# Will this change to a Trainium2 kernel pass its check?

The kernel runs 3 model parts in a row (electra, cnx2, lstm) on the 8 cores of one Trainium2 chip. It is written with Tile and Bass and kept as a source tree under src/, which a build step joins into one file. The check builds it, runs it in the instruction-level simulator with the race detector on, and compares the outputs with a reference. The source before the change passes.

## The change

~~~diff
--- a/src/cnx2/down.py
+++ b/src/cnx2/down.py
@@ -1,24 +1,33 @@
 from src.common.matmul import group
+from src.common.section import section
 from src.common.types import ACT, ALU, CORES, F32, P
 from src.cnx2.config import CT, FM, HALO, OWN, T
 from src.cnx2.plan import COLS
 def run(k, b, port, loads):
     nc, w, hid, ys = k.nc, k.sb(f"c{b}_wdown"), k.sb(f"c{b}_hid"), k.sb(f"c{b}_ys")
     lo = HALO if b == 0 else 0
-    for t in range(CT):
-        ps = k.ps(t, [P, T], F32, "down")
-        group(k, ps[:, :], [(w[:, m, t * P : (t + 1) * P], hid[:, m, :]) for m in range(FM)])
-        if t == 0:
-            loads(k.stream.gate())
-        out, in_, ls = ys[:, :, t, lo : lo + OWN], ps[:].rearrange("p (s c) -> p s c", c=OWN), COLS[b].col(k, "ls", t)
-        if t % 2:
-            nc.scalar.activation(out, in_, ACT.Copy, scale=ls)
-        else:
-            nc.vector.tensor_scalar_mul(out, in_, ls)
-    if lo:
-        hi = lo + OWN
-        nc.vector.tensor_copy(ys[:, 1:, :, :lo], ys[:, :-1, :, hi - lo : hi])
-        nc.vector.tensor_copy(ys[:, :-1, :, hi:], ys[:, 1:, :, lo : 2 * lo])
+    banks = [k.ps(t, [P, T], F32, "down") for t in range(CT)]
+    with section(k, f"down{b}") as s:
+        for t, ps in enumerate(banks):
+            last = group(k, ps[:, :], [(w[:, m, t * P : (t + 1) * P], hid[:, m, :]) for m in range(FM)])
+            out, in_, ls = ys[:, :, t, lo : lo + OWN], ps[:].rearrange("p (s c) -> p s c", c=OWN), COLS[b].col(k, "ls", t)
+            full = s.done(last, "pe")
+            if t % 2:
+                s.wait(nc.scalar, "pe", full)
+                s.done(nc.scalar.activation(out, in_, ACT.Copy, scale=ls), "act")
+            else:
+                s.wait(nc.vector, "pe", full)
+                s.done(nc.vector.tensor_scalar_mul(out, in_, ls), "dve")
+        if lo:
+            hi = lo + OWN
+            s.wait(nc.vector, "act", CT // 2)
+            s.wait(nc.vector, "dve", CT // 2)
+            s.done(nc.vector.tensor_copy(ys[:, 1:, :, :lo], ys[:, :-1, :, hi - lo : hi]), "dve")
+            s.done(nc.vector.tensor_copy(ys[:, :-1, :, hi:], ys[:, 1:, :, lo : 2 * lo]), "dve")
+        s.finished("pe", w, hid)
+        s.finished("act", *banks[1::2], ys)
+        s.finished("dve", *banks[::2], COLS[b].tile(k), ys)
+    loads(k.stream.gate())
     port.scatter(ys[:].rearrange("p s t c -> p s (t c)"), "R p S c -> S p R c")
 def prepare(k):
     ys = k.sb("c0_ys")
--- a/src/cnx2/output.py
+++ b/src/cnx2/output.py
@@ -1,18 +1,10 @@
-from src.common.clear import clear as clear_slots
-from src.common.matmul import copy
 from src.common.types import BF16, P
-from src.cnx2.config import CT, D, OWN
-def rows(k):
-    ps = k.ps(7, [P, D], BF16, "y1")
+from src.cnx2.config import CT, D, T
+TILES = T // P
+def rows(k, i):
+    x, y, ps = k.sb("l_xT"), k.sb(f"c_y{i % 2}"), k.ps(6 + i % 2, [P, D], BF16, "y1")
     for t in range(CT):
-        k.nc.tensor.transpose(ps[:OWN, t * P : (t + 1) * P], k.sb("c_yT")[:, t, :], k.sb("ident")[:, :])
-    copy(k, k.sb("c_y")[:, 0, :], ps[:OWN, :], act=True)
-def clear(k):
-    clear_slots(k, k.sb("c_y")[:, 1:, :])
-def piece(k, i, n):
-    y, rows = k.sb("c_y"), slice(i * OWN // n, (i + 1) * OWN // n)
-    return (y[rows], lambda r: y[rows, r, :]), y[rows, 0, :]
-def store(k):
-    y = k.sb("c_y")
-    k.nc.sync.dma_start(out=k.outs[1][:, :].rearrange("(r p) n -> p r n", p=OWN), in_=y[:])
+        k.nc.tensor.transpose(ps[:, t * P : (t + 1) * P], x[:, t, i * P : (i + 1) * P], k.sb("ident")[:, :])
+    k.nc.scalar.copy(y[:], ps[:])
+    k.nc.sync.dma_start(out=k.outs[1][i * P : (i + 1) * P, :], in_=y[:])
 
--- a/src/cnx2/plan.py
+++ b/src/cnx2/plan.py
@@ -35,7 +35,7 @@
 SPANS = [
     Span("c_mask", (P, WIDE), F32, "begin", "c0_sum"),
     Span("c_yT", (P, CT, OWN), BF16, "c1_sum", "l_recur"),
-    Span("c_y", (OWN, CORES, D), BF16, "begin", "l_recur"),
+    *[Span(f"c_y{i}", (P, D), BF16, "l_recur", "l_recur") for i in range(2)],
     *block_spans(0),
     *block_spans(1),
 ]
--- a/src/cnx2/up.py
+++ b/src/cnx2/up.py
@@ -1,16 +1,25 @@
 from src.common.matmul import group
+from src.common.section import section
 from src.common.types import ACT, ALU, F32, P
 from src.cnx2.config import CT, FM, T
 from src.cnx2.plan import COLS
 def run(k, b, loads):
-    w, h, hid, g = k.sb(f"c{b}_wup"), k.sb(f"c{b}_hTa"), k.sb(f"c{b}_hid"), k.sb(f"c{b}_grn")
-    for m in range(FM):
-        ps = k.ps(3 + m, [P, T], F32, "up")
-        group(k, ps[:, :], [(w[:, t, m * P : (m + 1) * P], h[:, :, t, :]) for t in range(CT)])
-        if m == 0:
-            loads(k.stream.gate())
-        k.nc.scalar.activation(hid[:, m, :], ps[:, :], ACT.Gelu_apprx_tanh, bias=COLS[b].col(k, "b_up", m))
-        k.nc.vector.scalar_tensor_tensor(
-            k.sb(f"c{b}_sq")[:], hid[:, m, :], 1.0, hid[:, m, :], ALU.mult, ALU.mult, accum_out=g[:, 0, m : m + 1]
-        )
+    nc, w, h, hid, g, sq = k.nc, *(k.sb(f"c{b}_{x}") for x in ("wup", "hTa", "hid", "grn", "sq"))
+    banks = [k.ps(3 + m, [P, T], F32, "up") for m in range(FM)]
+    with section(k, f"up{b}") as s:
+        for m, ps in enumerate(banks):
+            last = group(k, ps[:, :], [(w[:, t, m * P : (m + 1) * P], h[:, :, t, :]) for t in range(CT)])
+            s.wait(nc.scalar, "pe", s.done(last, "pe"))
+            gelu = nc.scalar.activation(hid[:, m, :], ps[:, :], ACT.Gelu_apprx_tanh, bias=COLS[b].col(k, "b_up", m))
+            s.wait(nc.vector, "act", s.done(gelu, "act"))
+            if m:
+                s.wait(nc.vector, "dve", m)
+            square = nc.vector.scalar_tensor_tensor(
+                sq[:], hid[:, m, :], 1.0, hid[:, m, :], ALU.mult, ALU.mult, accum_out=g[:, 0, m : m + 1]
+            )
+            s.done(square, "dve")
+        s.finished("pe", w, h)
+        s.finished("act", *banks, COLS[b].tile(k))
+        s.finished("dve", hid, sq, g)
+    loads(k.stream.gate())
 
--- a/src/common/kernel.py
+++ b/src/common/kernel.py
@@ -7,7 +7,7 @@
         self.arena = Arena(tc, stack, spans)
         self.stream = Stream(self)
         self.exchange = Exchange(self)
-        self._pid = None
+        self._pid, self.flags = None, {}
     @property
     def pid(self):
         if self._pid is None:
--- a/src/common/matmul.py
+++ b/src/common/matmul.py
@@ -2,15 +2,13 @@
 def group(k, out, pairs, start=True, stop=True):
     pairs = list(pairs)
     for i, (lhsT, rhs) in enumerate(pairs):
-        k.nc.tensor.matmul(out, lhsT, rhs, start=start and i == 0, stop=stop and i == len(pairs) - 1)
+        last = k.nc.tensor.matmul(out, lhsT, rhs, start=start and i == 0, stop=stop and i == len(pairs) - 1)
+    return last
 def turned(k, out, blocks):
     for i, b in enumerate(blocks):
         k.nc.tensor.matmul(out[:, i, :], b, k.sb("ident")[:, :], start=True, stop=True)
 def copy(k, out, in_, act):
-    if act:
-        k.nc.scalar.copy(out, in_)
-    else:
-        k.nc.vector.tensor_copy(out, in_)
+    return k.nc.scalar.copy(out, in_) if act else k.nc.vector.tensor_copy(out, in_)
 def scale_shift(k, out, in_, scale, shift, act):
     if act:
         k.nc.scalar.activation(out, in_, ACT.Identity, bias=shift, scale=scale)
--- a/src/common/params.py
+++ b/src/common/params.py
@@ -21,6 +21,8 @@
         raw, cols = k.sb(f"{self.name}_raw"), k.sb(f"{self.name}_cols")
         k.nc.tensor.transpose(ps[:, :], raw[:, :], k.sb("ident")[: self.rows, : self.rows])
         k.nc.vector.tensor_copy(cols[:, :], ps[:, :])
+    def tile(self, k):
+        return k.sb(f"{self.name}_cols")
     def col(self, k, key, i=0):
         c = self.first[key] + i
         return k.sb(f"{self.name}_cols")[:, c : c + 1]
--- /dev/null
+++ b/src/common/section.py
@@ -0,0 +1,37 @@
+from contextlib import contextmanager
+class Flag:
+    def __init__(self, k, name):
+        self.sem, self.count = k.tc.alloc_semaphore(name), 0
+    def raise_by(self, inst):
+        inst.then_inc(self.sem, 1)
+        self.count += 1
+        return self.count
+class Section:
+    def __init__(self, k, name):
+        self.k, self.name, self.flags, self.tiles, self.seen = k, name, {}, {}, {}
+    def flag(self, name):
+        if name not in self.flags:
+            pool = self.k.flags
+            if name not in pool:
+                pool[name] = Flag(self.k, f"flag_{name}")
+            pool[name].count = 0
+            self.flags[name], self.tiles[name] = pool[name], []
+        return self.flags[name]
+    def done(self, inst, flag):
+        return self.flag(flag).raise_by(inst)
+    def wait(self, engine, flag, count):
+        key = (id(engine), flag)
+        if count > self.seen.get(key, 0):
+            self.seen[key] = count
+            engine.wait_ge(self.flag(flag).sem, count)
+    def finished(self, flag, *tiles):
+        self.flag(flag)
+        self.tiles[flag] += [t[:] for t in tiles]
+@contextmanager
+def section(k, name):
+    s, done = Section(k, name), {}
+    with k.tc.tile_critical(name=name, done=done):
+        yield s
+        for flag, tiles in s.tiles.items():
+            done[(s.flags[flag].sem, s.flags[flag].count)] = tiles
+
--- a/src/electra/ffn.py
+++ b/src/electra/ffn.py
@@ -1,29 +1,39 @@
 from src.common.matmul import group
+from src.common.section import section
 from src.common.types import ACT, F32, P
 from src.electra.config import D, FT, KT, NR
 from src.electra.plan import COLS, PIECES
 from src.electra.proj import Sums, norm_transposed
 LEAD = 3
+BANKS = 4
 PER = FT // PIECES
-def up(k, m):
-    x, w, at = k.sb("e_x1T"), k.sb(f"e_wup{m // PER}"), (m % PER) * P
-    h = k.ps(2 + m % 4, [P, NR], F32, "h")
-    group(k, h[:, :], [(w[:, c, at : at + P], x[:, c, :]) for c in range(KT)])
-    k.nc.scalar.activation(k.sb("e_hid")[:, m, :], h[:, :], ACT.Gelu_apprx_tanh, bias=COLS.col(k, "b_up", m))
-def ffn(k, loads):
-    x, y = k.sb("e_x1T"), Sums(k, (6, 7), "y")
-    for m in range(LEAD):
-        up(k, m)
-    y.add(k.sb("ones")[:1, :NR], k.sb("e_orow")[:, D:])
-    for c in range(KT):
-        y.add_block(x[:, c, :], k.sb("ident")[:, :], c * P)
-    for m in range(FT):
-        if m + LEAD < FT:
-            up(k, m + LEAD)
-        y.add(k.sb("e_hid")[:, m, :], k.sb(f"e_wdown{m // PER}")[:, m % PER, :], stop=m == FT - 1)
-        if m in loads:
-            loads[m](k.stream.gate())
+def up(k, s, h, m):
+    x, w, at, ps = k.sb("e_x1T"), k.sb(f"e_wup{m // PER}"), (m % PER) * P, h[m % BANKS]
+    s.wait(k.nc.tensor, "act", m - BANKS + 1)
+    last = group(k, ps[:, :], [(w[:, c, at : at + P], x[:, c, :]) for c in range(KT)])
+    s.wait(k.nc.scalar, "up", s.done(last, "up"))
+    gelu = k.nc.scalar.activation(k.sb("e_hid")[:, m, :], ps[:, :], ACT.Gelu_apprx_tanh, bias=COLS.col(k, "b_up", m))
+    s.done(gelu, "act")
+def ffn(k):
+    x, hid, row = k.sb("e_x1T"), k.sb("e_hid"), k.sb("e_orow")
+    y, h = Sums(k, (6, 7), "y"), [k.ps(2 + i, [P, NR], F32, "h") for i in range(BANKS)]
+    with section(k, "ffn") as s:
+        for m in range(LEAD):
+            up(k, s, h, m)
+        y.add(k.sb("ones")[:1, :NR], row[:, D:])
+        for c in range(KT):
+            y.add_block(x[:, c, :], k.sb("ident")[:, :], c * P)
+        for m in range(FT):
+            if m + LEAD < FT:
+                up(k, s, h, m + LEAD)
+            s.wait(k.nc.tensor, "act", m + 1)
+            last = y.add(hid[:, m, :], k.sb(f"e_wdown{m // PER}")[:, m % PER, :], stop=m == FT - 1)
+        s.done(last, "down")
+        weights = [k.sb(f"e_w{x}{q}") for x in ("up", "down") for q in range(PIECES)]
+        s.finished("down", *y.ps, x, row, hid, k.sb("ones"), k.sb("ident"), *weights)
+        s.finished("act", *h, COLS.tile(k))
+        s.finished("up")
     return y
 def finish(k, y):
-    norm_transposed(k, y, "g_m", "b_m", k.sb("e_yT"), (1, 2, 3), (10, 5))
+    norm_transposed(k, y, "g_m", "b_m", k.sb("e_yT"), (1, 2, 3), (8, 4))
 
--- a/src/electra/output.py
+++ b/src/electra/output.py
@@ -9,10 +9,10 @@
     copy(k, k.sb("e_y")[:NR, 0, :], ps[:NR, :], act=True)
 def clear(k):
     clear_slots(k, k.sb("e_y")[:, 1:, :])
-def piece(k, i, n):
-    y, end = k.sb("e_y"), HEAD + HALO + OWN
-    rows = slice(i * -(-end // n), min((i + 1) * -(-end // n), end))
-    return (y[rows], lambda r: y[rows, r, :]), y[rows, 0, :]
+def send(k, behind):
+    y, n = k.sb("e_y"), HEAD + HALO + OWN
+    with k.exchange.open_rank0([(y[:n], lambda r: y[:n, r, :])], behind=behind) as send:
+        send([y[:n, 0, :]])
 def store(k):
     y, n, out = k.sb("e_y"), HEAD + HALO + OWN, k.outs[0]
     k.nc.sync.dma_start(out=out[:FIRST, :].rearrange("(r p) n -> p r n", p=HEAD), in_=y[:HEAD])
--- a/src/electra/proj.py
+++ b/src/electra/proj.py
@@ -10,8 +10,9 @@
         self.first = True
     def add(self, lhsT, rhs, stop=False):
         for h, ps in enumerate(self.ps):
-            self.k.nc.tensor.matmul(ps[:NR, :], lhsT, rhs[:, h * HALF : (h + 1) * HALF], start=self.first, stop=stop)
+            last = self.k.nc.tensor.matmul(ps[:NR, :], lhsT, rhs[:, h * HALF : (h + 1) * HALF], start=self.first, stop=stop)
         self.first = False
+        return last
     def add_block(self, lhsT, block, at):
         h, c = divmod(at, HALF)
         self.k.nc.tensor.matmul(self.ps[h][:NR, c : c + P], lhsT, block, start=False, stop=False)
@@ -31,5 +32,5 @@
 def project(k, sums):
     for c in range(KT):
         sums.add(k.sb("e_mixT")[:, c, :], k.sb("e_wo")[:, c, :], stop=c == KT - 1)
-    norm_transposed(k, sums, "g_a", "b_a", k.sb("e_x1T"), (2, 3, 4), (10, 4))
+    norm_transposed(k, sums, "g_a", "b_a", k.sb("e_x1T"), (2, 3, 4), (8, 4))
 
--- a/src/lstm/recur.py
+++ b/src/lstm/recur.py
@@ -1,7 +1,7 @@
 from src.lstm.cell import turn, update
 from src.lstm.config import B, CH, CU, STEPS
 from src.lstm.gates import Gates
-AHEAD = 9
+AHEAD = 6
 def first_gates(k):
     got = k.sb("l_xg")
     gates = Gates(k, 0, lambda t: got[:, 0, t, :B])
--- a/src/lstm/tail.py
+++ b/src/lstm/tail.py
@@ -1,8 +1,6 @@
 from src.cnx2 import output as c_output
 from src.common.warm import spin
-from src.electra import output as e_output
 from src.lstm import mlp, norm, output, plan, proj
-PIECES = 6
 class Tail:
     def __init__(self, k):
         self.k, self.sums = k, {}
@@ -15,11 +13,8 @@
             norm.turn(self.k, c, port)
     def between(self, step):
         k = self.k
-        if step < PIECES:
-            self.send_piece(step)
-        elif step == PIECES:
-            e_output.store(k)
-            c_output.store(k)
+        if step < c_output.TILES:
+            c_output.rows(k, step)
         if step == 3:
             self.open_proj(0)
         elif step == 4:
@@ -44,12 +39,6 @@
         elif step == 11:
             self.open_proj(2)
             norm.turned(k, 1)
-    def send_piece(self, i):
-        k = self.k
-        pieces = [e_output.piece(k, i, PIECES), c_output.piece(k, i, PIECES)]
-        arrived = k.sb("l_h")[:1, i + 1, 0, :1]
-        with k.exchange.open_rank0([slot for slot, _ in pieces], behind=arrived) as send:
-            send([src for _, src in pieces])
     def load(self, step):
         k = self.k
         if step < 4:
@@ -71,7 +60,7 @@
         with mlp.open_down(k, 1) as port:
             mlp.scatter(k, 1, port)
         output.rows(k, 1)
-        opened, src = output.open_send(k, range(2), "out0", behind=plan.of(k, 2, "nTa")[:1, 0, 0, :1])
+        opened, src = output.open_send(k, range(1), "out0", behind=plan.of(k, 2, "nTa")[:1, 0, 0, :1])
         with opened as send:
             send([src])
         with mlp.open_down(k, 2) as port:
@@ -79,12 +68,12 @@
             mlp.partial(k, 2)
             mlp.scatter(k, 2, port)
         output.store(k, 0)
-        output.store(k, 1)
         banks = output.open_rows(k, 2)
-        opened, src = output.open_send(k, range(2, 3), "out1")
+        opened, src = output.open_send(k, range(1, 3), "out1")
         with opened as send:
             spin(k, 2, 6)
             output.close_rows(k, 2, banks)
             send([src])
+        output.store(k, 1)
         output.store(k, 2)
 
--- a/src/schedule.py
+++ b/src/schedule.py
@@ -1,5 +1,5 @@
 from concourse import mybir
-from src.cnx2 import conv, down, grn, output as c_output, plan as c_plan, taps, total, up
+from src.cnx2 import conv, down, grn, plan as c_plan, taps, total, up
 from src.common import consts
 from src.common.types import ACT, ALL
 from src.common.warm import spin
@@ -38,7 +38,10 @@
     spin(k, 5, 12)
     proj.project(k, ps)
     k.stage("e_ffn")
-    y = ffn.ffn(k, {0: lambda g: c_plan.load_weights(k, 0, g), 8: lambda g: c_plan.load_weights(k, 1, g)})
+    gate = k.stream.gate()
+    for b in range(2):
+        c_plan.load_weights(k, b, gate)
+    y = ffn.ffn(k)
     taps.build(k, 0)
     taps.bias(k, 0)
     k.stage("e_out")
@@ -72,13 +75,16 @@
         conv.residual(k)
         taps.bias(k, 1)
         taps.build(k, 1, range(4))
-    c_output.clear(k) if b == 0 else l_output.clear(k)
+    if b:
+        l_output.clear(k)
     spin(k, 7, 11)
     with ex(k.sb(f"c{b}_sums")[:]) as port:
         k.stage(f"c{b}_up")
         up.run(k, b, loads["up"])
         if b == 0:
             begin.count(k)
+        else:
+            e_output.store(k)
         grn.run(k, b, port)
     if b:
         begin.select(k)
@@ -95,6 +101,7 @@
 def cnx2(k):
     block(k, 0)
     k.stage("c0_sum")
+    e_output.send(k, k.sb("c0_yr")[:1, 0, :1])
     total.first(k)
     block(k, 1)
     with k.exchange.open(k.sb("l_xg")[:]) as port:
@@ -103,7 +110,6 @@
         port.gather(k.sb("c_yT")[:], "R p t c -> S p R t c")
 def lstm(k):
     k.stage("l_begin")
-    c_output.rows(k)
     begin.double_gate(k, ["l_bin", *[f"l_wback{r}" for r in range(12)]])
     begin.first_state(k)
     l_plan.COLS.build(k, 7)
~~~

## Review

The diff adds src/common/section.py, which wraps matmul groups in tile_critical with semaphores reused by name through k.flags, and sets pool[name].count to 0 for each new section. Which lines of lib define tile_critical and alloc_semaphore?

~~~text
$ grep -rnE 'tile_critical|def alloc_semaphore|sem_clear|clear_sem|free_semaphore' lib/concourse
(library or docs, not printed)
~~~

The grep pointed to lib/concourse/tile_rust.pyi, alloc_semaphore at line 734 and tile_critical at line 849. What does the tile_critical stub say of the done argument and of semaphore values at a second section?

~~~text
$ cat -n lib/concourse/tile_rust.pyi | sed -n '849,926p'
(library or docs, not printed)
~~~

The stub at line 849 of lib/concourse/tile_rust.pyi gives the signature of tile_critical and says nothing of clearing or of entry order. Which pages of docs describe a section with done?

~~~text
$ grep -rnE 'tile_critical|done=' docs
(library or docs, not printed)
~~~

The grep pointed to docs/trainium-docs/programming-models/02-tile.md, lines 118 to 160. By line 147 of that page, the values in done= count from the section's entry, so one semaphore can serve several sections. So k.flags with count 0 looks allowed. What does that page say of same-engine hazards in a body (the pipeline of one engine), of listed tiles, and of waits at entry?

~~~text
$ cat -n docs/trainium-docs/programming-models/02-tile.md | sed -n '116,174p'
(library or docs, not printed)
~~~

Lines 147 to 174 of 02-tile.md set out what Tile orders when done= is given. In the diff down.py lists COLS under dve although ACT also reads it. How does src/schedule.py order the stages of a block?

~~~text
$ cat -n src/schedule.py | sed -n '22,101p'
22	    e_plan.load_residual(k)
23	    e_output.clear(k)
24	    spin(k, 7, 7)
25	    k.stage("e_qkv")
26	    qkv.transpose_x(k)
27	    spin(k, 7, 3)
28	    qkv.project(k)
29	    k.stage("e_attn")
30	    with k.exchange.open(k.sb("e_mixT")[:]) as port:
31	        attention.attend(k)
32	        port.scatter(k.sb("e_mix")[:], "R (p a) S c -> S (R p) a c", a=4)
33	    k.nc.scalar.preload_act_table(ACT.Gelu_apprx_tanh)
34	    k.stage("e_proj")
35	    e_plan.COLS.build(k, 6)
36	    ps = proj.open_sums(k)
37	    c_plan.COLS[0].build(k, 7)
38	    spin(k, 5, 12)
39	    proj.project(k, ps)
40	    k.stage("e_ffn")
41	    y = ffn.ffn(k, {0: lambda g: c_plan.load_weights(k, 0, g), 8: lambda g: c_plan.load_weights(k, 1, g)})
42	    taps.build(k, 0)
43	    taps.bias(k, 0)
44	    k.stage("e_out")
45	    ffn.finish(k, y)
46	    conv.take(k)
47	LOADS = {
48	    "begin": (
49	        lambda k, g: l_plan.load_input(k, g, range(5)),
50	        lambda k, g: l_plan.load_offset(k, g),
51	    ),
52	    "up": (
53	        lambda k, g: l_plan.load_input(k, g, range(5, 12)),
54	        lambda k, g: l_plan.load_state(k, g, range(4, 12)),
55	    ),
56	    "down": (
57	        lambda k, g: l_plan.load_state(k, g, range(4)),
58	        lambda k, g: [l_plan.load_small(k, g), l_plan.load_proj(k, g)],
59	    ),
60	}
61	def block(k, b):
62	    ex, loads = k.exchange.open, {name: lambda g, f=f: f[b](k, g) for name, f in LOADS.items()}
63	    with ex(k.sb(f"c{b}_hTa")[:]) as port:
64	        k.stage(f"c{b}_conv")
65	        loads["begin"](k.stream.gate())
66	        if b == 0:
67	            down.prepare(k)
68	        conv.run(k, b, port)
69	    if b == 0:
70	        c_plan.COLS[1].build(k, 6)
71	        e_output.rows(k)
72	        conv.residual(k)
73	        taps.bias(k, 1)
74	        taps.build(k, 1, range(4))
75	    c_output.clear(k) if b == 0 else l_output.clear(k)
76	    spin(k, 7, 11)
77	    with ex(k.sb(f"c{b}_sums")[:]) as port:
78	        k.stage(f"c{b}_up")
79	        up.run(k, b, loads["up"])
80	        if b == 0:
81	            begin.count(k)
82	        grn.run(k, b, port)
83	    if b:
84	        begin.select(k)
85	    spin(k, 7, 5)
86	    with ex(k.sb(f"c{b}_yr")[:]) as port:
87	        k.stage(f"c{b}_down")
88	        grn.scale(k, b)
89	        down.run(k, b, port, loads["down"])
90	    if b == 0:
91	        taps.build(k, 1, range(4, 6))
92	    else:
93	        begin.double_gate(k, [f"l_win{t}" for t in range(12)])
94	    spin(k, 7, 13)
95	def cnx2(k):
96	    block(k, 0)
97	    k.stage("c0_sum")
98	    total.first(k)
99	    block(k, 1)
100	    with k.exchange.open(k.sb("l_xg")[:]) as port:
101	        k.stage("c1_sum")
~~~

The diff reads tile l_xT and writes c_y0 and c_y1 in l_recur. Where does src/cnx2/plan.py give the spans of the columns, of c0_yr and of the weights, and which stage ends them?

~~~text
$ cat -n src/cnx2/plan.py | sed -n '1,60p'
1	import concourse.bass as bass
2	import numpy as np
3	from src.common.arena import Span
4	from src.common.params import Columns
5	from src.common.types import BF16, CORES, F32, P
6	from src.cnx2.config import BLOCKS, CT, D, FM, FS, HALO, OWN, T, TAPS, WIDE
7	COLS = [
8	    Columns(f"c{b}", dict(taps=TAPS * CT, g=CT, b=CT, b_down=CT, ls=CT, b_up=FM, grn=FM), "begin", "c0_conv", f"c{b}_sum")
9	    for b in range(BLOCKS)
10	]
11	def block_spans(b):
12	    c = f"c{b}_"
13	    cols = WIDE if b == 0 else OWN
14	    return [
15	        Span(c + "wup", (P, CT, FS), BF16, "begin", c + "up"),
16	        Span(c + "wdown", (P, FM, D), BF16, "begin", c + "down"),
17	        Span(c + "diag", (P, CT, TAPS, P), BF16, "begin", c + "conv"),
18	        Span(c + "bl", (P, CT), F32, "begin", c + "sum"),
19	        *([Span(c + "x", (P, CT, WIDE), BF16, "c0_sum", c + "conv")] if b else []),
20	        Span(c + "res", (P, CT, cols), F32, "e_out" if b == 0 else "c0_sum", c + "sum"),
21	        Span(c + "n", (OWN, D), BF16, c + "conv", c + "conv"),
22	        Span(c + "hT", (P, CT, OWN), BF16, c + "conv", c + "up"),
23	        Span(c + "hTa", (P, CORES, CT, OWN), BF16, "e_ffn" if b == 0 else "c0_down", c + "up"),
24	        Span(c + "hid", (P, FM, T), BF16, c + "up", c + "down"),
25	        Span(c + "sq", (P, T), BF16, c + "up", c + "up"),
26	        Span(c + "grn", (P, 4, FM), F32, c + "up", c + "down"),
27	        Span(c + "sum1", (1, 1), F32, c + "up", c + "down"),
28	        Span(c + "sums", (1, CORES, 1), F32, c + "conv", c + "down"),
29	        Span(c + "ys", (P, CORES, CT, cols), BF16, c + "conv", c + "sum"),
30	        Span(c + "yr", (P, CORES, CT * cols), BF16, c + "conv", c + "sum"),
31	        Span(c + "st", (OWN, 2, 6), F32, c + "conv", c + "conv"),
32	        Span(c + "mv", (OWN, 4), F32, c + "conv", c + "conv"),
33	        *COLS[b].spans,
34	    ]
35	SPANS = [
36	    Span("c_mask", (P, WIDE), F32, "begin", "c0_sum"),
37	    Span("c_yT", (P, CT, OWN), BF16, "c1_sum", "l_recur"),
38	    Span("c_y", (OWN, CORES, D), BF16, "begin", "l_recur"),
39	    *block_spans(0),
40	    *block_spans(1),
41	]
42	def specs(all8):
43	    out = {}
44	    for b in range(BLOCKS):
45	        out |= {f"cnx2_w_up{b}": (None, all8), f"cnx2_w_down{b}": (all8, None), f"cnx2_b_up{b}": (all8,), f"cnx2_grn{b}": (all8,)}
46	    return out
47	def load_params(k, b):
48	    i = k.ins
49	    rows = lambda name: i[f"cnx2_{name}{b}"][:].rearrange("(t p) -> t p", p=P)
50	    src = dict(g=rows("g_a"), b=rows("b_a"), b_down=rows("b_down"), ls=rows("ls"), b_up=rows("b_up"), grn=rows("grn"))
51	    src["taps"] = i[f"cnx2_taps{b}"][:, :].rearrange("j (t p) -> (j t) p", p=P)
52	    COLS[b].load(k, src)
53	def load_mask(k):
54	    inside = np.ones((CORES, WIDE), np.float32)
55	    inside[0, :HALO] = inside[-1, -HALO:] = 0.0
56	    table, mask = k.nc.inline_tensor(inside, "c_inside"), k.sb("c_mask")
57	    k.stream.load(mask, [(mask[:], table[bass.ds(k.pid, 1), :].partition_broadcast(P))])
58	def load_weights(k, b, gate):
59	    i, ld = k.ins, k.stream.load
60	    wu, wd = k.sb(f"c{b}_wup"), k.sb(f"c{b}_wdown")
~~~

Lines 8 to 33 of src/cnx2/plan.py end the columns of block b at its sum stage; schedule.py lines 61 to 94 give the order of a block's conv, up and down stages. The loads handed to up and down now take their gate after the section, and the weight loads of c_plan take theirs before ffn. Which lines of src/common/stream.py define gate and use it?

~~~text
$ grep -rnE 'def |gate|wait_|then_inc|"e_y"|l_xT|xT"|rank0|AHEAD|after=|behind' src/common/stream.py
4:    def __init__(self, k):
7:    def gate(self):
9:    def load(self, tile, pairs, queue="sp", gate=None):
15:                engine.dma_start(out=out, in_=in_).then_inc(sem, 16)
16:        if gate:
17:            after(self.k, section, gate, "loads run between exchanges")
~~~

Lines 88 and 89 of src/schedule.py take down.run right after grn.scale and hand it the loads, which down.py calls with a gate. Which engine does the instruction of gate use in src/common/stream.py, and how do loads wait for it?

~~~text
$ cat -n src/common/stream.py | sed -n '1,60p'
1	from src.common.order import after
2	RING = 16
3	class Stream:
4	    def __init__(self, k):
5	        self.k, self.count = k, 0
6	        self.ring = [k.tc.alloc_semaphore(f"stream_{i}") for i in range(RING)]
7	    def gate(self):
8	        return self.k.nc.tensor.nop()
9	    def load(self, tile, pairs, queue="sp", gate=None):
10	        sem = self.ring[self.count % RING]
11	        self.count += 1
12	        engine = {"sp": self.k.nc.sync, "act": self.k.nc.scalar}[queue]
13	        with self.k.tc.tile_critical(name="load", done={(sem, 16 * len(pairs)): [tile[:]]}) as section:
14	            for out, in_ in pairs:
15	                engine.dma_start(out=out, in_=in_).then_inc(sem, 16)
16	        if gate:
17	            after(self.k, section, gate, "loads run between exchanges")
~~~

src/common/stream.py lines 1 to 17 show that gate is a nop on PE, and that each load is its own section with one of 16 semaphores, ordered after the gate by after if it is given one. The diff sets AHEAD to 6 in src/lstm/recur.py and puts rows on banks 6 and 7. When does the recurrence call between and load?

~~~text
$ cat -n src/lstm/recur.py | sed -n '1,60p'
1	from src.lstm.cell import turn, update
2	from src.lstm.config import B, CH, CU, STEPS
3	from src.lstm.gates import Gates
4	AHEAD = 9
5	def first_gates(k):
6	    got = k.sb("l_xg")
7	    gates = Gates(k, 0, lambda t: got[:, 0, t, :B])
8	    gates.state(stop=False)
9	    return gates
10	def run(k, now, load, between):
11	    h, x = k.sb("l_h"), k.sb("l_xT")
12	    for step in range(STEPS):
13	        slot = h[:, step + 1].rearrange("p (a j) b -> p a (j b)", j=CH)
14	        with k.exchange.open(slot, stream="state") as port:
15	            now.state() if step else now.inputs(stop=True)
16	            load(step)
17	            hb = update(k, step, now.ps)
18	            now = None
19	            if step + 1 < STEPS:
20	                rows = slice((step + 1) * B, (step + 2) * B)
21	                now = Gates(k, step + 1, lambda t, rows=rows: x[:, t, rows])
22	                now.inputs(AHEAD)
23	            hs = turn(k, step, hb)
24	            port.gather(hs[:], "R (p a) c -> S (R p) a c", a=CU // 16)
25	            if now:
26	                now.inputs()
27	        between(step)
~~~

The diff reads l_xT as x[:, t, columns], writes banks 6 and 7 and stores e_y at another stage. Which lines of src place l_xT and e_y, and who takes banks through k.ps?

~~~text
$ grep -rnE 'l_xT|"xT"|"e_y"|"l_y|k\.ps\(|def (ps|open_rank0|open_send|after)|^(T|OWN|D|CT|FM|FS|STEPS|B|CH|CU) =|OWN =|stages|STAGES' src
src/electra/proj.py:9:        self.k, self.ps = k, [k.ps(b, [P, HALF], F32, name) for b in banks]
src/electra/config.py:2:T = 640
src/electra/config.py:4:D = 512
src/electra/config.py:13:OWN = (T - FIRST) // CORES
src/electra/output.py:6:    ps = k.ps(6, [P, D], BF16, "y0")
src/electra/output.py:9:    copy(k, k.sb("e_y")[:NR, 0, :], ps[:NR, :], act=True)
src/electra/output.py:11:    clear_slots(k, k.sb("e_y")[:, 1:, :])
src/electra/output.py:13:    y, end = k.sb("e_y"), HEAD + HALO + OWN
src/electra/output.py:17:    y, n, out = k.sb("e_y"), HEAD + HALO + OWN, k.outs[0]
src/electra/plan.py:34:    Span("e_y", (NR, CORES, D), BF16, "begin", "l_recur"),
src/electra/attention.py:10:    s, q = k.ps(2 * (i % 2), [P, 2, BANK_F32], F32, "s"), k.sb("e_qT")[:, i * P : (i + 1) * P]
src/electra/attention.py:20:    t = k.ps(4 + i % 2, [P, NT, P], BF16, "pT")
src/electra/attention.py:25:    o, pT = k.ps(6 + i % 2, [E, P], F32, "o"), k.sb(f"e_pT{i % 2}")
src/electra/ffn.py:10:    h = k.ps(2 + m % 4, [P, NR], F32, "h")
src/electra/qkv.py:9:        ps, x = k.ps(t % 4, [P, KT, P], F32, "xT"), k.sb(f"e_x{t}")
src/electra/qkv.py:14:    qk = k.ps(4, [P, 2, BANK_F32], F32, "qk")
src/electra/qkv.py:23:    xT, row, ones, v = k.sb("e_xT"), k.sb("e_brow"), k.sb("ones"), k.ps(7, [P, NT, E], F32, "v")
src/cnx2/down.py:9:        ps = k.ps(t, [P, T], F32, "down")
src/cnx2/grn.py:9:    ps = k.ps(6, [P, 1], F32, "size")
src/cnx2/grn.py:21:    tot = k.ps(5, [P, CORES], F32, "sizes")
src/cnx2/config.py:2:T = 384
src/cnx2/config.py:3:D = 768
src/cnx2/config.py:4:CT = D // P
src/cnx2/config.py:6:FS = FF // CORES
src/cnx2/config.py:7:FM = FS // P
src/cnx2/config.py:9:OWN = T // CORES
src/cnx2/output.py:6:    ps = k.ps(7, [P, D], BF16, "y1")
src/cnx2/total.py:6:    ps = k.ps(6, [P, CT, cols], F32, "total")
src/cnx2/conv.py:25:    diag, banks = k.sb(f"c{b}_diag"), [k.ps(h, [P, HALF], F32, "conv") for h in range(2)]
src/cnx2/up.py:8:        ps = k.ps(3 + m, [P, T], F32, "up")
src/common/params.py:20:        ps = k.ps(bank, [P, self.rows], BF16, f"{self.name}_t")
src/common/stages.py:1:STAGES = (
src/common/stages.py:8:ORDER = {name: i for i, name in enumerate(STAGES)}
src/common/stages.py:9:LAST = STAGES[-1]
src/common/transpose.py:3:    ps, ident = k.ps(bank, [P, len(which), rows], BF16, name), k.sb("ident")
src/common/warm.py:3:    z, ps = k.sb("zeros"), k.ps(bank, [P, BANK_F32], F32, "spin")
src/common/arena.py:3:from src.common.stages import ORDER, STAGES
src/common/arena.py:49:        assert ORDER[s.born] <= self.now <= ORDER[s.dies], f"{name} is not in use in stage {STAGES[self.now]}"
src/common/order.py:3:def after(k, late, early, reason):
src/common/consts.py:3:from src.common.stages import LAST
(67 lines in all)
~~~

recur.py lines 10 to 27 read l_xT by 32-token rows if B is that, and call between after port.gather; the cnx2 banks in the list include t, 3 plus m, 5, 6 and 7. The cut list did not show l_xT or the banks of src/lstm. Which lines write l_xT and l_xg, and which banks do gates, turn and proj hold?

~~~text
$ grep -rnE 'l_xT|k\.ps\(|l_xg|def open_send|open_rank0|"l_recur"|^(B|STEPS|T) =|transposed\(|Sums\(|def out_src|l_y|turned\(' src/lstm
src/lstm/gates.py:6:        self.ps = k.ps(step % 2, [P, GATES, CU], F32, "gates")
src/lstm/recur.py:6:    got = k.sb("l_xg")
src/lstm/recur.py:11:    h, x = k.sb("l_h"), k.sb("l_xT")
src/lstm/proj.py:7:        self.ps = k.ps(3, [P, HS], F32, "z")
src/lstm/proj.py:13:        k, x = self.k, self.k.sb("l_xT")
src/lstm/proj.py:28:    sums = Sums(k, c)
src/lstm/norm.py:9:def turned(k, c):
src/lstm/norm.py:10:    norms.turned(k, (5, 6), of(k, c, "n"), HT - 2, Q, COLS.cols(k, "g_m"), COLS.cols(k, "b_m"), of(k, c, "nT"))
src/lstm/norm.py:14:    turned(k, c)
src/lstm/config.py:2:STEPS = 12
src/lstm/config.py:3:B = 32
src/lstm/config.py:4:T = STEPS * B
src/lstm/output.py:9:        ps = k.ps((4, 5, 6, 7)[n], [P, NW], F32, "last")
src/lstm/output.py:17:    y, out = of(k, c, "yr"), k.sb("l_y")
src/lstm/output.py:25:    clear_slots(k, k.sb("l_y")[:])
src/lstm/output.py:26:def open_send(k, parts, stream, behind=None):
src/lstm/output.py:27:    y = k.sb("l_y")[:, parts.start : parts.stop, :]
src/lstm/output.py:28:    return k.exchange.open_rank0([(y, lambda r: y[r * Q : (r + 1) * Q])], stream, behind), y[:Q]
src/lstm/output.py:30:    k.nc.sync.dma_start(out=k.outs[2][c * ROWS : (c + 1) * ROWS, :], in_=k.sb("l_y")[:, c, :])
src/lstm/tail.py:46:            norm.turned(k, 1)
src/lstm/tail.py:51:        with k.exchange.open_rank0([slot for slot, _ in pieces], behind=arrived) as send:
src/lstm/mlp.py:8:        ps = k.ps(6 + m % 2, [P, ROWS], F32, "mup")
src/lstm/mlp.py:15:        ps = k.ps((7, 4, 5)[n], [P, 512], F32, "mdown")
src/lstm/cell.py:15:    ps, hs = k.ps(2, [P, P], BF16, "hT"), k.sb(f"l_hs{i}")
src/lstm/plan.py:12:        Span(l + "z", (ROWS, ZW), F32, "l_recur", "l_out"),
src/lstm/plan.py:13:        Span(l + "zr", (Q, CORES, ZW), F32, "l_recur", "l_out"),
src/lstm/plan.py:14:        Span(l + "mv", (Q, 4), F32, "l_recur", "l_out"),
src/lstm/plan.py:15:        Span(l + "n", (Q, H), BF16, "l_recur", "l_out"),
src/lstm/plan.py:16:        Span(l + "nT", (P, HT, Q), BF16, "l_recur", "l_out"),
src/lstm/plan.py:17:        Span(l + "nTa", (P, CORES, HT, Q), BF16, "l_recur", "l_out"),
src/lstm/plan.py:18:        Span(l + "hid", (P, FM, ROWS), BF16, "l_recur", "l_out"),
src/lstm/plan.py:19:        Span(l + "ys", (ROWS, H), BF16, "l_recur", "l_out"),
src/lstm/plan.py:20:        Span(l + "yr", (ROWS, H), BF16, "l_recur", "l_out"),
src/lstm/plan.py:27:    *[Span(f"l_win{t}", (P, GATES, HS), BF16, "c0_conv", "l_recur") for t in range(KT)],
src/lstm/plan.py:28:    *[Span(f"l_wback{r}", (P, GATES, HS), BF16, "c0_down", "l_recur") for r in range(KR)],
src/lstm/plan.py:29:    Span("l_bin", (1, GATES, HS), BF16, "c0_conv", "l_recur"),
src/lstm/plan.py:35:    Span("l_c", (P, CU), F32, "l_begin", "l_recur"),
src/lstm/plan.py:36:    Span("l_xg", (P, CORES, CT, POS), BF16, "c1_down", "l_recur"),
src/lstm/plan.py:37:    Span("l_xT", (P, CT, T), BF16, "l_begin", "l_out"),
src/lstm/plan.py:39:    *[Span(f"l_s{i}", (P, GATES, CU), F32, "l_begin", "l_recur") for i in range(2)],
(48 lines in all)
~~~

The src/lstm lines put gates on banks 0 and 1, turn on 2 and proj on 3, so rows on 6 and 7 use none of these; they did not show a writer of l_xT. Which lines of src write l_xT, which use hid and grn after a section, and how does exchange treat behind?

~~~text
$ grep -rnE 'l_xT|l_xg|_hid"|_grn"|step < 4|behind|(copy|add|activation)\(x(T|t)?[\[,]|e_output\.|c_output\.' src
src/electra/plan.py:30:    Span("e_hid", (P, FT, NR), BF16, "e_ffn", "e_ffn"),
src/electra/ffn.py:12:    k.nc.scalar.activation(k.sb("e_hid")[:, m, :], h[:, :], ACT.Gelu_apprx_tanh, bias=COLS.col(k, "b_up", m))
src/electra/ffn.py:23:        y.add(k.sb("e_hid")[:, m, :], k.sb(f"e_wdown{m // PER}")[:, m % PER, :], stop=m == FT - 1)
src/cnx2/down.py:6:    nc, w, hid, ys = k.nc, k.sb(f"c{b}_wdown"), k.sb(f"c{b}_hid"), k.sb(f"c{b}_ys")
src/cnx2/grn.py:7:    nc, g = k.nc, k.sb(f"c{b}_grn")
src/cnx2/grn.py:18:    nc, g, hid, sums, ones = k.nc, k.sb(f"c{b}_grn"), k.sb(f"c{b}_hid"), k.sb(f"c{b}_sums"), k.sb("ones_f")
src/cnx2/up.py:6:    w, h, hid, g = k.sb(f"c{b}_wup"), k.sb(f"c{b}_hTa"), k.sb(f"c{b}_hid"), k.sb(f"c{b}_grn")
src/schedule.py:23:    e_output.clear(k)
src/schedule.py:71:        e_output.rows(k)
src/schedule.py:75:    c_output.clear(k) if b == 0 else l_output.clear(k)
src/schedule.py:100:    with k.exchange.open(k.sb("l_xg")[:]) as port:
src/schedule.py:106:    c_output.rows(k)
src/common/exchange.py:24:    def open_rank0(self, slots, stream="out", behind=None):
src/common/exchange.py:26:        if behind is not None:
src/common/exchange.py:27:            self.k.nc.gpsimd.tensor_copy(self.k.sb("scrap")[:1, :1], behind)
src/lstm/recur.py:6:    got = k.sb("l_xg")
src/lstm/recur.py:11:    h, x = k.sb("l_h"), k.sb("l_xT")
src/lstm/proj.py:13:        k, x = self.k, self.k.sb("l_xT")
src/lstm/output.py:26:def open_send(k, parts, stream, behind=None):
src/lstm/output.py:28:    return k.exchange.open_rank0([(y, lambda r: y[r * Q : (r + 1) * Q])], stream, behind), y[:Q]
src/lstm/tail.py:21:            e_output.store(k)
src/lstm/tail.py:22:            c_output.store(k)
src/lstm/tail.py:49:        pieces = [e_output.piece(k, i, PIECES), c_output.piece(k, i, PIECES)]
src/lstm/tail.py:51:        with k.exchange.open_rank0([slot for slot, _ in pieces], behind=arrived) as send:
src/lstm/tail.py:55:        if step < 4:
src/lstm/tail.py:74:        opened, src = output.open_send(k, range(2), "out0", behind=plan.of(k, 2, "nTa")[:1, 0, 0, :1])
src/lstm/plan.py:36:    Span("l_xg", (P, CORES, CT, POS), BF16, "c1_down", "l_recur"),
src/lstm/plan.py:37:    Span("l_xT", (P, CT, T), BF16, "l_begin", "l_out"),
src/lstm/begin.py:5:    got, x = k.sb("l_xg"), k.sb("l_xT")
src/lstm/begin.py:7:    k.nc.vector.tensor_copy(x[:, 0], got[:, 0])
src/lstm/begin.py:9:        k.nc.gpsimd.tensor_copy(x[:, r], got[:, r])
~~~

The last lines show src/lstm/begin.py lines 5 to 9 copying l_xg into l_xT on DVE and GpSimd, and src/common/exchange.py line 27 making behind a GpSimd copy. They did not show the body of grn.py or the rest of exchange.py, so those points stay open. How does the check of the changed kernel end?

## Verdict

1. The change puts the matmul loops of ffn, up and down into sections with done, moves the weight gates, and sends and stores e_y earlier. The cnx2 rows now come from l_xT.
2. Before, Tile ordered the accesses of these matmul loops. In the new bodies the kernel's waits order the instructions against each other. In up, ACT waits for pe, DVE waits for act, and a dve wait orders the writes of sq. In ffn, PE waits for act m - BANKS + 1 before reusing a bank, and m + 1 before reading hid.
3. Shared flags: by 02-tile.md lines 147 and 157 the values of a listed semaphore count from entry, and increments made by a section are held back until the count of the section before it on that semaphore has been reached; by line 174 this leaves out increments from other cores. The flags are all listed and take no increments from other cores, so resetting count to 0 is sound.
4. The risk that weighs most is down.py: ACT reads the columns for odd t, but they are listed under dve only. In block 0 DVE waits for act 3 (CT is 768/128 = 6). In block 1 ys is listed under act, its scatter waits for those reads, and the columns live until c1_sum (plan.py lines 8 to 33), so a later reuse is likely behind it.
5. The rows need 384/128 = 3 steps. Banks 6 and 7 are free of gates (0, 1), turn (2) and proj (3). begin.py lines 5 to 9 fill l_xT. c_y0 and c_y1 take less memory than c_y.
6. Open: the bodies of grn.py and of exchange.py were not read, nor was the order of the early e_y store against arrivals on SP. Both are likely ordered by Tile. Passing is the likely result.

Forecast: passes.

## The check

~~~text
tile_stack_electra_cnx2_lstm.py: 45 modules, 1405 lines
Relative error of output 0 in the simulator: 4.383e-03
Relative error of output 1 in the simulator: 5.747e-03
Relative error of output 2 in the simulator: 6.816e-03
1 passed
~~~

## What the pass rests on

The check passed with three outputs inside tolerance, and that does not show which wait carries the change. In the ffn body PE reads hid, which ACT writes, and by 02-tile.md line 118 Tile adds no waits between the instructions of a body. What does the check report when the wait for act m + 1 is taken away?

In src/electra/ffn.py the PE wait for act at m + 1 guards the read of hid[:, m, :] by the down matmuls against the Gelu on ACT that writes it. The other PE wait on act, in up, guards bank reuse: for up(m + 3) it reaches only m, so it covers slice m - 1 and not slice m, and the last steps have no such wait. Tile adds none between the instructions of the body. Without it the matmul of slice m has no order after its Gelu, so the race detector should report a data race on e_hid between PE and ACT.

~~~diff
--- a/src/electra/ffn.py
+++ b/src/electra/ffn.py
@@ -26,7 +26,6 @@
         for m in range(FT):
             if m + LEAD < FT:
                 up(k, s, h, m + LEAD)
-            s.wait(k.nc.tensor, "act", m + 1)
             last = y.add(hid[:, m, :], k.sb(f"e_wdown{m // PER}")[:, m % PER, :], stop=m == FT - 1)
         s.done(last, "down")
         weights = [k.sb(f"e_w{x}{q}") for x in ("up", "down") for q in range(PIECES)]
~~~

Data race: the simulator should stop with RaceCondition on e_hid in the ffn section, between the Gelu activation that writes a slice on ACT and the down matmul that reads it on PE.

~~~text
tile_stack_electra_cnx2_lstm.py: 45 modules, 1404 lines
E   concourse.bass_interp.WorkerRaceCondition: Worker process crashed during simulation: 1 (exit code 1), 2 (exit code 1), 3 (exit code 1), 4 (exit code 1), 5 (exit code 1), 6 (exit code 1), 7 (exit code 1), 8 (exit code 1)
E   Worker 1 raised bass_rust.RaceCondition: Single-core race (core 0)
E   READ(e_hid_580) without proper synchronization with prior op WRITE(e_hid_580) which is Activation instruction #28, but this READ is only synchronized with Activation instructions through #27.
E   Prior Instruction I-594 : ACT Activation wait:S[DVE_88]>=38 out=[dt.bfloat16@e_hid_580_set:[[1376, 128], [1, 86]]] in=[dt.float32@h_43_583_set:[[86, 128], [1, 86]], dt.float32@e_cols_489_set:[[32, 128], [1, 1]], 1, 0] func=ActivationFunctionType.Gelu_apprx_tanh  update:S[flag_act]++1 layer=timed_kernel
E   Current Instruction I-619 :  PE Matmult wait:S[stream_10]>=16 out=[dt.float32@y_41_581_set:[[256, 86], [1, 256]]] in=[dt.bfloat16@e_wdown0_169_set:[[2048, 128], [1, 256]], dt.bfloat16@e_hid_580_set:[[1376, 128], [1, 86]]] start_tensor_calc=False stop_tensor_calc=False tile_size=(128, 128) tile_position=(0, 0)  layer=timed_kernel
E   Prior WRITE AP: PhysicalAccessPattern(ap=[[1376, 128], [1, 86]], offset=0, dtype=dt.bfloat16, dynamic_ap_info=None, memref='e_hid_580', memsetref='e_hid_580_set', shape_register=None, bass_ap=None)
E   Current READ AP: PhysicalAccessPattern(ap=[[1376, 128], [1, 86]], offset=0, dtype=dt.bfloat16, dynamic_ap_info=None, memref='e_hid_580', memsetref='e_hid_580_set', shape_register=None, bass_ap=None)
E   Shadow view of prior WRITE:335
E   Shadow view of current READ:335
E   Prior Instruction Traceback:
E     File "test_sim_stack_electra_cnx2_lstm.py", line 1161, in test_tile_stack_electra_cnx2_lstm
E       _rtest()
E     File "test_sim_stack_electra_cnx2_lstm.py", line 867, in test_tile_stack_electra_cnx2_lstm
E       _ret = tile_stack_electra_cnx2_lstm_kernel(tc, ins, outs)
E     File "src/main.py:8, in tile_stack_electra_cnx2_lstm_kernel
E       schedule__run(common_kernel__Kernel(tc, ins, outs, stack, schedule__spans()))
E     File "src/schedule.py:127, in schedule__run
E       schedule__electra(k)
E     File "src/schedule.py:44, in schedule__electra
E       y = electra_ffn__ffn(k)
E     File "src/electra/ffn.py:22, in electra_ffn__ffn
E       electra_ffn__up(k, s, h, m)
E     File "src/electra/ffn.py:15, in electra_ffn__up
E       gelu = k.nc.scalar.activation(k.sb("e_hid")[:, m, :], ps[:, :], common_types__ACT.Gelu_apprx_tanh, bias=electra_plan__COLS.col(k, "b_up", m))
E   Current Instruction Traceback:
E     File "test_sim_stack_electra_cnx2_lstm.py", line 1161, in test_tile_stack_electra_cnx2_lstm
E       _rtest()
E     File "test_sim_stack_electra_cnx2_lstm.py", line 867, in test_tile_stack_electra_cnx2_lstm
E       _ret = tile_stack_electra_cnx2_lstm_kernel(tc, ins, outs)
E     File "src/main.py:8, in tile_stack_electra_cnx2_lstm_kernel
E       schedule__run(common_kernel__Kernel(tc, ins, outs, stack, schedule__spans()))
E     File "src/schedule.py:127, in schedule__run
E       schedule__electra(k)
E     File "src/schedule.py:44, in schedule__electra
E       y = electra_ffn__ffn(k)
E     File "src/electra/ffn.py:29, in electra_ffn__ffn
E       last = y.add(hid[:, m, :], k.sb(f"e_wdown{m // electra_ffn__PER}")[:, m % electra_ffn__PER, :], stop=m == electra_config__FT - 1)
E     File "src/electra/proj.py:13, in add
E       last = self.k.nc.tensor.matmul(ps[:electra_config__NR, :], lhsT, rhs[:, h * electra_proj__HALF : (h + 1) * electra_proj__HALF], start=self.first, stop=stop)
E   caused by RuntimeError: in instruction I-619: OpDebugInfo(OpDebugInfoData { op_name: None, tensorizer_id: None, filename: Some("tile_stack_electra_cnx2_lstm.py"), lineno: Some(1082), bass_funcname: Some("electra_proj__Sums.add"), kernel_name: Some("test_tile_stack_electra_cnx2_lstm:timed_kernel"), 
E   (The other workers' errors are in this exception's `raised`, and on stderr.)
1 failed
~~~

## Why

In the section of src/electra/ffn.py, ACT writes each slice of e_hid with a Gelu that increments flag_act, and PE waits for act at m + 1 before the down matmul reads slice m. The changed kernel passed with that wait. With that line alone removed, worker 1 raised a RaceCondition: the matmul's READ of e_hid was synchronized only with Activation instructions through #27, while the Gelu that wrote it was #28. The runs do not isolate the waits in up.py and down.py, the lists given to finished, the moved loads or the earlier send and store of e_y. In these runs, the kernel passed while each down matmul in ffn was ordered after the Gelu that writes its e_hid slice, and failed when the wait giving that order was taken away.

Read before the verdict: lib/concourse/tile_rust.pyi:849-926, docs/trainium-docs/programming-models/02-tile.md:116-174, src/schedule.py:22-101, src/cnx2/plan.py:1-60, src/common/stream.py:1-60, src/lstm/recur.py:1-60.
